# Will this change to a Trainium2 kernel pass its check?

The kernel runs 3 model parts in a row (pe, gru, lumina) on the 8 cores of one Trainium2 chip. It is written with Tile and Bass and kept as a source tree under src/, which a build step joins into one file. The check builds it, runs it in the instruction-level simulator with the race detector on, and compares the outputs with a reference. The source before the change passes.

## The change

~~~diff
--- a/src/pe/attention.py
+++ b/src/pe/attention.py
@@ -4,10 +4,12 @@
 PIECES = ((0, 640), (640, 640))
 BANKS_MAX, BANKS_SCORE, BANKS_OUT = (0, 2), (4, 5), (6, 7)
 JOBS = [(j, h) for j in range(len(CHUNKS)) for h in range(2)]
+LEAD = 3
+LATER = (1, 2, 3)
 class State:
     def __init__(self):
         self.max_ring, self.score_ring = softmax.Pass(BANKS_MAX), softmax.Pass(BANKS_SCORE)
-        self.rows, self.weighed, self.logs, self.divided = {}, {}, {}, {}
+        self.rows, self.scored, self.weighed, self.logs, self.inverse, self.divided = {}, {}, {}, {}, {}, {}
 def max_units(k, s, job):
     sb, nc = k.sb, k.nc
     j, h = job
@@ -22,27 +24,22 @@
         mark = k.dve.mark(nc.vector.reduce_max(out=m, in_=sb.pe_m2[:, h, 0:tiles], axis=AXIS.X))
         s.rows[job] = softmax.max_rows(k, m, mark, tiles, s.max_ring, sb.pe_qa[64:65, h, t0 : t0 + n])
     return [lambda t=t, i=i: unit(t, i) for t in range(tiles) for i in range(2)] + [finish]
-def weigh(k, s, job, beside):
-    sb = k.sb
-    j, h = job
+def score(k, s, job, t):
+    sb, (j, h) = k.sb, job
     _, _, t0, n, _, _ = CHUNKS[j]
     probs = (sb.pe_PT0, sb.pe_PT1)[h]
-    out = sb.bank(BANKS_OUT[h])[:, 0:n]
-    scored, beside = {}, list(beside)
-    k.pe.after(k.act, s.rows[job])
-    for t in range(TILES + 2):
-        if t < TILES:
-            free = (k.pe, s.weighed.get((j - 1, h, t)))
-            scored[t] = softmax.score_unit(k, s.score_ring, sb.pe_qa[:, h, t0 : t0 + n], sb.pe_ka[:, h, t * P : (t + 1) * P], n, SCALE, probs[:, t, 0:n], free)
-        if beside:
-            beside.pop(0)()
-        if t >= 2:
-            u = t - 2
-            if u == 0:
-                k.pe.after(k.dve, s.divided.get((j - 1, h)))
-            s.weighed[j, h, u] = softmax.value_unit(k, out, sb.pe_va[:, u, h * P : h * P + P], probs[:, u, 0:n], scored[u], u == 0, u == TILES - 1)
-    for rest in beside:
-        rest()
+    if t == 0:
+        k.pe.after(k.act, s.rows[job])
+    free = (k.pe, s.weighed.get((j - 1, h, t)))
+    s.scored[job, t] = softmax.score_unit(k, s.score_ring, sb.pe_qa[:, h, t0 : t0 + n], sb.pe_ka[:, h, t * P : (t + 1) * P], n, SCALE, probs[:, t, 0:n], free)
+def value(k, s, job, t):
+    sb, (j, h) = k.sb, job
+    n = CHUNKS[j][3]
+    probs = (sb.pe_PT0, sb.pe_PT1)[h]
+    if t == 0:
+        k.pe.after(k.dve, s.divided.get((j - 1, h)))
+        k.pe.after(k.act, s.logs.get((j - 1, h)))
+    s.weighed[j, h, t] = softmax.value_unit(k, sb.bank(BANKS_OUT[h])[:, 0:n], sb.pe_va[:, t, h * P : h * P + P], probs[:, t, 0:n], s.scored[job, t], t == 0, t == TILES - 1)
 def log_sums(k, s, job):
     j, h = job
     n = CHUNKS[j][3]
@@ -50,22 +47,22 @@
     k.act.after(k.pe, s.weighed[j, h, TILES - 1])
     k.act.after(k.dve, s.divided.get((j - 1, 1)))
     s.logs[job] = k.act.mark(softmax.log(k, k.sb.pe_ln[mine, 0:n], k.sb.bank(BANKS_OUT[h])[sums, 0:n]))
+def invert(k, s, j):
+    n = CHUNKS[j][3]
+    for h in range(2):
+        k.act.after(k.act, s.logs[j, h])
+    s.inverse[j] = k.act.mark(softmax.inverse(k, k.sb.pe_rl[:, 0:n], k.sb.pe_ln[:, 0:n]))
 def divide(k, s, j):
     sb, nc = k.sb, k.nc
     _, _, _, n, each, own = CHUNKS[j]
+    k.dve.after(k.act, s.inverse[j])
     for h in range(2):
-        k.act.after(k.act, s.logs[j, h])
-    inverse = k.act.mark(softmax.inverse(k, sb.pe_rl[:, 0:n], sb.pe_ln[:, 0:n]))
-    def scale():
-        k.dve.after(k.act, inverse)
-        for h in range(2):
-            mine = softmax.halves(h == 1)[0]
-            src = sb.bank(BANKS_OUT[h])[mine, 0:n].rearrange("p (c w) -> p c w", w=each)
-            rec = sb.pe_rl[mine, 0:n].rearrange("p (c w) -> p c w", w=each)
-            s.divided[j, h] = k.dve.mark(nc.vector.tensor_mul(sb.pe_mix[mine, :, own : own + each], src, rec))
-        k.pool.after(k.dve, s.divided[j, 1])
-        k.x.scatter(f"mix{j}", sb.pe_mixall[:, :, own : own + each], sb.pe_mix[:, :, own : own + each])
-    return scale
+        mine = softmax.halves(h == 1)[0]
+        src = sb.bank(BANKS_OUT[h])[mine, 0:n].rearrange("p (c w) -> p c w", w=each)
+        rec = sb.pe_rl[mine, 0:n].rearrange("p (c w) -> p c w", w=each)
+        s.divided[j, h] = k.dve.mark(nc.vector.tensor_mul(sb.pe_mix[mine, :, own : own + each], src, rec))
+    k.pool.after(k.dve, s.divided[j, 1])
+    k.x.scatter(f"mix{j}", sb.pe_mixall[:, :, own : own + each], sb.pe_mix[:, :, own : own + each])
 def run(k, p):
     s = State()
     last = len(CHUNKS) - 1
@@ -75,18 +72,25 @@
     k.pe.after(k.dve, p.values[last])
     k.pe.after(k.pool, p.blank)
     tables.use(k, tables.ATTENTION)
-    for unit in max_units(k, s, JOBS[0]):
-        unit()
-    scale = None
-    for i, job in enumerate(JOBS):
-        beside = max_units(k, s, JOBS[i + 1]) if i + 1 < len(JOBS) else []
-        if scale:
-            beside.insert(min(2, len(beside)), scale)
-            scale = None
-        weigh(k, s, job, beside)
-        log_sums(k, s, job)
-        if job[1] == 1:
-            scale = divide(k, s, job[0])
-    scale()
+    maxes = [call for job in JOBS for call in max_units(k, s, job)]
+    units = [(job, t) for job in JOBS for t in range(TILES)]
+    later = {}
+    for _ in range(9 + LEAD):
+        maxes.pop(0)()
+    for i in range(len(units) + 2 + LATER[-1]):
+        if i < len(units):
+            score(k, s, *units[i])
+        if maxes:
+            maxes.pop(0)()
+        if 2 <= i < len(units) + 2:
+            job, t = units[i - 2]
+            value(k, s, job, t)
+            if t == TILES - 1:
+                later.setdefault(i + LATER[0], []).append(lambda job=job: log_sums(k, s, job))
+                if job[1] == 1:
+                    later.setdefault(i + LATER[1], []).append(lambda j=job[0]: invert(k, s, j))
+                    later.setdefault(i + LATER[2], []).append(lambda j=job[0]: divide(k, s, j))
+        for call in later.pop(i, ()):
+            call()
     return s
 
~~~

## Review

The diff replaces the per-job weigh loop by one flat loop over score, max and value units, with LEAD and LATER offsets. How are the banks, max units and finish function defined in the unchanged file, before the change?

~~~text
$ cat -n src/pe/attention.py | sed -n '1,80p'
1	from src.common import softmax, tables
2	from src.common.names import AXIS, P
3	from src.pe.config import CHUNKS, SCALE, TILES
4	PIECES = ((0, 640), (640, 640))
5	BANKS_MAX, BANKS_SCORE, BANKS_OUT = (0, 2), (4, 5), (6, 7)
6	JOBS = [(j, h) for j in range(len(CHUNKS)) for h in range(2)]
7	class State:
8	    def __init__(self):
9	        self.max_ring, self.score_ring = softmax.Pass(BANKS_MAX), softmax.Pass(BANKS_SCORE)
10	        self.rows, self.weighed, self.logs, self.divided = {}, {}, {}, {}
11	def max_units(k, s, job):
12	    sb, nc = k.sb, k.nc
13	    j, h = job
14	    _, _, t0, n, _, _ = CHUNKS[j]
15	    tiles = n // P
16	    def unit(t, i):
17	        k0, width = PIECES[i]
18	        softmax.max_unit(k, s.max_ring, sb.pe_qa[:, h, t0 + t * P : t0 + (t + 1) * P], sb.pe_ka[:, h], k0, width, sb.pe_m2[:, h, t, i : i + 1])
19	    def finish():
20	        m = sb.pe_m1[:, h, 0:tiles]
21	        k.dve.after(*s.max_ring.read[s.max_ring.count - 1])
22	        mark = k.dve.mark(nc.vector.reduce_max(out=m, in_=sb.pe_m2[:, h, 0:tiles], axis=AXIS.X))
23	        s.rows[job] = softmax.max_rows(k, m, mark, tiles, s.max_ring, sb.pe_qa[64:65, h, t0 : t0 + n])
24	    return [lambda t=t, i=i: unit(t, i) for t in range(tiles) for i in range(2)] + [finish]
25	def weigh(k, s, job, beside):
26	    sb = k.sb
27	    j, h = job
28	    _, _, t0, n, _, _ = CHUNKS[j]
29	    probs = (sb.pe_PT0, sb.pe_PT1)[h]
30	    out = sb.bank(BANKS_OUT[h])[:, 0:n]
31	    scored, beside = {}, list(beside)
32	    k.pe.after(k.act, s.rows[job])
33	    for t in range(TILES + 2):
34	        if t < TILES:
35	            free = (k.pe, s.weighed.get((j - 1, h, t)))
36	            scored[t] = softmax.score_unit(k, s.score_ring, sb.pe_qa[:, h, t0 : t0 + n], sb.pe_ka[:, h, t * P : (t + 1) * P], n, SCALE, probs[:, t, 0:n], free)
37	        if beside:
38	            beside.pop(0)()
39	        if t >= 2:
40	            u = t - 2
41	            if u == 0:
42	                k.pe.after(k.dve, s.divided.get((j - 1, h)))
43	            s.weighed[j, h, u] = softmax.value_unit(k, out, sb.pe_va[:, u, h * P : h * P + P], probs[:, u, 0:n], scored[u], u == 0, u == TILES - 1)
44	    for rest in beside:
45	        rest()
46	def log_sums(k, s, job):
47	    j, h = job
48	    n = CHUNKS[j][3]
49	    mine, sums = softmax.halves(h == 1)
50	    k.act.after(k.pe, s.weighed[j, h, TILES - 1])
51	    k.act.after(k.dve, s.divided.get((j - 1, 1)))
52	    s.logs[job] = k.act.mark(softmax.log(k, k.sb.pe_ln[mine, 0:n], k.sb.bank(BANKS_OUT[h])[sums, 0:n]))
53	def divide(k, s, j):
54	    sb, nc = k.sb, k.nc
55	    _, _, _, n, each, own = CHUNKS[j]
56	    for h in range(2):
57	        k.act.after(k.act, s.logs[j, h])
58	    inverse = k.act.mark(softmax.inverse(k, sb.pe_rl[:, 0:n], sb.pe_ln[:, 0:n]))
59	    def scale():
60	        k.dve.after(k.act, inverse)
61	        for h in range(2):
62	            mine = softmax.halves(h == 1)[0]
63	            src = sb.bank(BANKS_OUT[h])[mine, 0:n].rearrange("p (c w) -> p c w", w=each)
64	            rec = sb.pe_rl[mine, 0:n].rearrange("p (c w) -> p c w", w=each)
65	            s.divided[j, h] = k.dve.mark(nc.vector.tensor_mul(sb.pe_mix[mine, :, own : own + each], src, rec))
66	        k.pool.after(k.dve, s.divided[j, 1])
67	        k.x.scatter(f"mix{j}", sb.pe_mixall[:, :, own : own + each], sb.pe_mix[:, :, own : own + each])
68	    return scale
69	def run(k, p):
70	    s = State()
71	    last = len(CHUNKS) - 1
72	    for i in range(len(CHUNKS)):
73	        for which in range(2):
74	            k.pe.after(p.turns[i, which].adder, p.turns[i, which].done)
75	    k.pe.after(k.dve, p.values[last])
76	    k.pe.after(k.pool, p.blank)
77	    tables.use(k, tables.ATTENTION)
78	    for unit in max_units(k, s, JOBS[0]):
79	        unit()
80	    scale = None
~~~

The removed lines of the diff show that scale sat third in beside, so it ran at t=2 just before the value unit with u=0 asked for divided[j-1, h]. The diff puts divide three steps after the last value of head 1, while the next chunk's first value comes one step after. src/pe/attention.py does not show what after does with a missing mark and how the softmax helpers place their waits. Where are after, mark, Pass, max_unit, score_unit, value_unit and max_rows defined in src?

~~~text
$ grep -rnE 'def (after|mark|max_unit|max_rows|score_unit|value_unit|log|inverse|halves|use|scatter|bank)\b|class ' src
src/main.py:11:class Kern:
src/pe/norm.py:5:class Norm:
src/pe/layer.py:10:class Loads:
src/pe/project.py:29:class Chunks:
src/pe/attention.py:7:class State:
src/gru/layer.py:16:class Entry:
src/gru/steps.py:7:class Steps:
src/common/arena.py:16:class Arena:
src/common/arena.py:31:    def bank(self, first, count=1):
src/common/lines.py:1:class Line:
src/common/lines.py:7:    def mark(self, inst):
src/common/lines.py:15:    def after(self, line, value):
src/common/lines.py:19:class Batch:
src/common/stream.py:2:class Stream:
src/common/tables.py:5:def use(k, name):
src/common/results.py:2:class Rows:
src/common/rope.py:2:class Tables:
src/common/rope.py:21:class Turn:
src/common/exchange.py:1:class Exchange:
src/common/exchange.py:16:    def scatter(self, key, dst, src, behind=None):
src/common/softmax.py:2:class Pass:
src/common/softmax.py:11:def max_unit(k, ring, q, keys, k0, n, out):
src/common/softmax.py:21:def max_rows(k, m, mark, count, ring, q_row):
src/common/softmax.py:32:def score_unit(k, ring, q, keys, n, scale, probs, probs_free):
src/common/softmax.py:41:def value_unit(k, out, values, probs, probs_mark, first, last):
src/common/softmax.py:44:def halves(odd):
src/common/softmax.py:46:def log(k, out, sums):
src/common/softmax.py:48:def inverse(k, out, logs):
src/build.py:43:class Module:
src/build.py:112:            self.edit(n.lineno, line.index(n.name.encode(), line.index(b"class " if isinstance(n, ast.ClassDef) else b"def ", n.col_offset) + 4), n.name, self.prefix + n.name)
src/lumina/layer.py:11:class Beside:
~~~

The grep put mark and after in src/common/lines.py and the unit helpers in src/common/softmax.py. What do after and mark do, in particular with a value of None?

~~~text
$ cat -n src/common/lines.py | sed -n '1,40p'
1	class Line:
2	    def __init__(self, tc, engine, name):
3	        self.e, self.name = engine, name
4	        self.sem = tc.alloc_semaphore(f"line_{name}")
5	        self.n = 0
6	        self.seen = {}
7	    def mark(self, inst):
8	        inst.then_inc(self.sem, 1)
9	        self.n += 1
10	        return self.n
11	    def chain(self, inst):
12	        value = self.mark(inst)
13	        self.after(self, value)
14	        return value
15	    def after(self, line, value):
16	        if value and self.seen.get(line.name, 0) < value:
17	            self.e.wait_ge(line.sem, value)
18	            self.seen[line.name] = value
19	class Batch:
20	    def __init__(self, tc, name):
21	        self.name, self.sem, self.n = name, tc.alloc_semaphore(f"batch_{name}"), 0
22	    def load(self, engine, out, in_):
23	        engine.dma_start(out=out, in_=in_).then_inc(self.sem, 16)
24	        self.n += 16
25	        return self
26	    def done(self, line):
27	        if line.seen.get(self.name, 0) < self.n:
28	            line.e.wait_ge(self.sem, self.n)
29	            line.seen[self.name] = self.n
~~~

after skips a None value (lines.py 15-16). The grep listed the helpers of src/common/softmax.py at lines 2 to 48. The waits inside them decide the order around the score and max banks. Which marks do score_unit, value_unit, max_unit and max_rows wait on, and what engine does each use?

~~~text
$ cat -n src/common/softmax.py | sed -n '1,60p'
1	from src.common.names import ACT, AXIS, P
2	class Pass:
3	    def __init__(self, banks):
4	        self.banks, self.count, self.written, self.read = banks, 0, {}, {}
5	    def take(self, k):
6	        u = self.count
7	        self.count += 1
8	        if u >= len(self.banks):
9	            k.pe.after(*self.read[u - len(self.banks)])
10	        return u, self.banks[u % len(self.banks)]
11	def max_unit(k, ring, q, keys, k0, n, out):
12	    nc = k.nc
13	    u, bank = ring.take(k)
14	    ps = k.sb.bank(bank, 2)
15	    for at in range(0, n, 512):
16	        m = min(512, n - at)
17	        inst = nc.tensor.matmul(ps[:, at : at + m], lhsT=q, rhs=keys[:, k0 + at : k0 + at + m], start=True, stop=True)
18	    ring.written[u] = k.pe.mark(inst)
19	    k.dve.after(k.pe, ring.written[u])
20	    ring.read[u] = (k.dve, k.dve.mark(nc.vector.reduce_max(out=out, in_=ps[:, 0:n], axis=AXIS.X)))
21	def max_rows(k, m, mark, count, ring, q_row):
22	    nc = k.nc
23	    u, bank = ring.take(k)
24	    ps = k.sb.bank(bank)[64:65, 0 : count * P]
25	    k.pe.after(k.dve, mark)
26	    for i in range(count):
27	        inst = nc.tensor.matmul(ps[:, i * P : (i + 1) * P], lhsT=m[:, i : i + 1], rhs=k.sb.k_minus[:, :], start=True, stop=True)
28	    ring.written[u] = k.pe.mark(inst)
29	    k.act.after(k.pe, ring.written[u])
30	    ring.read[u] = (k.act, k.act.mark(nc.scalar.copy(q_row, ps)))
31	    return ring.read[u][1]
32	def score_unit(k, ring, q, keys, n, scale, probs, probs_free):
33	    nc = k.nc
34	    u, bank = ring.take(k)
35	    ps = k.sb.bank(bank)[:, 0:n]
36	    ring.written[u] = k.pe.mark(nc.tensor.matmul(ps, lhsT=keys, rhs=q, start=True, stop=True))
37	    k.act.after(k.pe, ring.written[u])
38	    k.act.after(*probs_free)
39	    ring.read[u] = (k.act, k.act.mark(nc.scalar.activation(out=probs, in_=ps, func=ACT.Exp, scale=scale)))
40	    return ring.read[u][1]
41	def value_unit(k, out, values, probs, probs_mark, first, last):
42	    k.pe.after(k.act, probs_mark)
43	    return k.pe.mark(k.nc.tensor.matmul(out, lhsT=values, rhs=probs, start=first, stop=last))
44	def halves(odd):
45	    return (slice(64, 128), slice(0, 64)) if odd else (slice(0, 64), slice(64, 128))
46	def log(k, out, sums):
47	    return k.nc.scalar.activation(out=out, in_=sums, func=ACT.Ln)
48	def inverse(k, out, logs):
49	    return k.nc.scalar.activation(out=out, in_=logs, func=ACT.Exp, scale=-1.0)
~~~

The helpers show PE waits on reads of the ring two units back, on probs marks and, in max_rows, on the DVE mark of the row maxima. attention.py line 3 imports CHUNKS and TILES from src/pe/config.py, and the length of each job in the flat loop depends on TILES. What does the file set?

~~~text
$ cat -n src/pe/config.py | sed -n '1,30p'
1	from src.common.names import CORES, P
2	TOKENS, WIDTH, HIDDEN = 1280, 1024, 4096
3	KC = WIDTH // P
4	HEAD = 64
5	TILES = TOKENS // P
6	OWN = TOKENS // CORES
7	SLOTS = 16
8	EPS = 1e-5
9	SCALE = 0.125
10	CHUNKS = ((0, 4, 0, 512, 64, 0), (4, 4, 512, 512, 64, 64), (8, 2, 1024, 256, 32, 128))
11	def columns(ap, chunk):
12	    _, blocks, at, n, _, _ = chunk
13	    return ap[:, at : at + n].rearrange("p (c i b) -> p i c b", c=CORES, i=blocks)
~~~

The config lines gave three CHUNKS with 512, 512 and 256 columns and TOKENS 1280, so TILES is 1280 / P. They left P as an imported name, so the number of tiles in a job is not printed yet. It fixes the step of each value and divide. What do names.py and the other files of src/common set P and CORES to?

~~~text
$ grep -rnE '(^|[ ,])(P|CORES)(, [A-Z]+)* = ' src
src/common/names.py:6:CORES = 8
src/common/names.py:7:P = 128
~~~

names.py gives P 128 so TILES is 10, and with 10 tiles per job value(1,0,0) runs at i=22 while divide(0) runs at i=24, so its wait on divided is lost. Hazards: bank 6 overwritten before divide; pe_m1, pe_m2 and row 64 under LEAD; probs reuse; pe_ln and pe_rl reuse. Only lines of Line order accesses to bank 6, as far as printed. The docs may say what the check reports for unordered PSUM accesses. Which docs pages speak of races or of PSUM accumulation?

~~~text
$ grep -rnE '[Rr]ace|accumulat' docs
(library or docs, not printed)
~~~

How Tile treats these accesses is open. Where does src use critical sections or scheduling?

~~~text
$ grep -rnE 'tile_critical|critical|whole\(|manual_schedule|schedule' src
src/main.py:1:from src import schedule
src/main.py:35:    schedule.run(k)
src/common/arena.py:28:    def whole(self, names):
src/common/sections.py:3:    return k.tc.tile_critical(name=name)
src/common/sections.py:8:    done = {(fin, len(lines)): [*k.sb.whole(uses), *(b[:, :, :] for b in buffers)]}
src/common/sections.py:9:    with k.tc.tile_critical(name=name, done=done):
~~~

Bank 6 stays open; what are the sections of sections.py lines 3-9?

~~~text
$ cat -n src/common/sections.py | sed -n '1,40p'
1	from contextlib import contextmanager
2	def trunk(k, name):
3	    return k.tc.tile_critical(name=name)
4	@contextmanager
5	def passage(k, name, uses, buffers=()):
6	    fin = k.tc.alloc_semaphore(f"fin_{name}")
7	    lines = (k.pe, k.act, k.dve, k.pool, k.sp)
8	    done = {(fin, len(lines)): [*k.sb.whole(uses), *(b[:, :, :] for b in buffers)]}
9	    with k.tc.tile_critical(name=name, done=done):
10	        yield
11	        for line in lines:
12	            line.after(line, line.n)
13	            line.e.nop().then_inc(fin, 1)
~~~

sections.py shows that trunk is a tile_critical. Does the Tile page say whether a critical section adds synchronisation between its own instructions?

~~~text
$ grep -rnE '[Cc]ritical' docs/trainium-docs/programming-models/02-tile.md
(library or docs, not printed)
~~~

02-tile.md line 118 says that between the instructions of one section Tile inserts no waits. Does src/schedule.py put pe.run inside trunk or passage?

~~~text
$ cat -n src/schedule.py | sed -n '1,40p'
1	from src.common.results import Rows
2	from src.common.sections import passage, trunk
3	from src.gru import layer as gru
4	from src.lumina import enter, plan
5	from src.lumina import layer as lumina
6	from src.pe import layer as pe
7	from src.pe import mlp
8	def run(k):
9	    sb = k.sb
10	    y0, y1, y2 = Rows(k, "y0", 160, 1024), Rows(k, "y1", 96, 768), Rows(k, "y2", 32, 1536)
11	    with trunk(k, "trunk"):
12	        y, entry = pe.run(k)
13	        lumina.prefetch_late(k)
14	        beside = lumina.Beside(k)
15	        def rows_of_y0():
16	            wide, narrow = mlp.rows(k, y)
17	            y0.send(k, 0, 128, sb.pe_y0n[:, 0], (k.act, wide))
18	            y0.send(k, 128, 32, sb.pe_y0n[0:32, 1], (k.dve, narrow))
19	            return (k.act, wide), (k.dve, narrow)
20	        g, late, early = gru.run(k, entry, beside.calls(rows_of_y0))
21	        x = enter.norm_and_send(k, g, late, y0.pieces[-1])
22	        y1.send(k, 64, 32, sb.g_y1[0:32, 1], (k.act, late))
23	        y0.arrived(k, k.sp)
24	    y0.store(k, k.outs[0], 10, 0)
25	    with passage(k, "heads", plan.HEADS_USE, (y1.buf,)):
26	        lumina.heads(k, early, beside.angles, x, y1)
27	        y1.arrived(k, k.sp)
28	    y1.store(k, k.outs[1], 6, 0)
29	    with passage(k, "tail", plan.TAIL_USE, (y2.buf,)):
30	        rows = lumina.tail(k, x)
31	        y2.send(k, 0, 32, sb.l_yn[:, :], (k.act, rows))
32	        k.x.departed(k.pool, k.x.sent)
33	        y2.arrived(k, k.sp)
34	    y2.store(k, k.outs[2], 2, 0)
~~~

schedule.py lines 11-12 put pe.run inside trunk, a critical section, so bank 6 has just the waits written in src. Line 42's wait is lost: value(1,0,0) runs at i=22, divide(0) at i=24, and lines.py 16 skips None. The check is to show whether PE on bank 6 races with the DVE divide.

## Verdict

1. The change flattens the six jobs of 10 tiles and delays log_sums, invert and divide by 1, 2 and 3 steps.
2. Before: scale was third in beside, so divided[0, 0] was set before value(1,0,0) waited on it (old lines 37-42).
3. Now: the last value of (0,1) is at i=21, value(1,0,0) at i=22, divide(0) at i=24. divided.get((0,0)) is None, and Line.after skips it. The added wait on logs[0,0] covers ACT's log, not the DVE read. For chunk 1 the steps are 42 and 44.
4. Other orders: ACT's score at i=23 precedes invert, so divide follows value(1,0,0). DVE's max reduce at i=24 puts divide also after value(1,0,1). Values t=2 to 4 (i=24 to 26) stay unordered with it: PE's ring waits there reach at most the reduce of i=24, issued before divide. PE writes bank 6 while DVE reads it. Tile inserts no waits between trunk's own instructions.
5. Closed: bank 7 (value(1,1,0) at i=32, after 24); probs by weighed; pe_ln and pe_rl by log_sums' wait on divided[j-1, 1], set at i=24 before i=32; row maxima: 12 + 10q calls, at most all 46, precede job q, needing 9, 18, 27, 36, 41, 46. Emitted waits name earlier marks, so a deadlock is unlikely.
6. The bank 6 race weighs most and should fire; divide would also read wrong values for head 0 of chunk 0.

Forecast: data race.

## The check

~~~text
tile_stack_pe_gru_lumina.py: 44 modules, 1706 lines
E   concourse.bass_interp.WorkerRaceCondition: Worker process crashed during simulation: 1 (exit code 1), 2 (exit code 1), 3 (exit code 1), 4 (exit code 1), 5 (exit code 1), 6 (exit code 1), 7 (exit code 1), 8 (exit code 1)
E   Worker 1 raised bass_rust.PsumBankConflict: PSUM bank conflict (core 0): DVE READ(psum_banks) and the earlier PE WRITE(psum_banks) both use PSUM bank 6, partitions 0-31, and nothing orders them: the earlier instruction is PE instruction #419 and engine DVE is only synchronized with PE instructions through #414. Two engines may not access one 2048-byte PSUM bank within the same 32-partition quadrant at the same time, reads included and whether or not their bytes overlap (here partitions 0-127 on PE and 0-63 on DVE): the bank is one single-ported RAM per partition and the hardware does not arbitrate. On trn2 the NEFF runs to completion and NRT reports TRAINIUM_NC_ERROR_TYPE_PSUM_COLLISION (NRT_EXEC_COMPLETED_WITH_ERR, code 1004), a colliding read can return corrupted data and a colliding Activation or DVE write is mostly dropped; measured for every pairing of a PE write, an Activation read or write and a DVE read or write in one block, clean across quadrants and across banks. Order the two with a semaphore wait, or put them on different banks. (neuron-cc's scheduler fences such pai
E   Prior Instruction I-1252 :  PE Matmult out=[dt.float32@psum_banks_set+3072:[[4096, 128], [1, 512]]] in=[dt.bfloat16@timed_kernel/pe_PT0_137_set+1536:[[5120, 128], [1, 512]], dt.bfloat16@timed_kernel/pe_va_130_set+768:[[2560, 128], [1, 128]]] start_tensor_calc=False stop_tensor_calc=False tile_size=(128, 128) tile_position=(0, 0)  update:S[line_pe]++1 layer=timed_kernel
E   Current Instruction I-1239 : DVE TensorTensor wait:S[line_act]>=56 out=[dt.bfloat16@timed_kernel/pe_mix_143_set:[[1280, 64], [160, 8], [1, 64]]] in=[dt.float32@psum_banks_set+3072:[[4096, 64], [1, 512]], dt.float32@timed_kernel/pe_rl_142_set:[[512, 64], [1, 512]]] op=AluOpType.mult  update:S[line_dve]++1 layer=timed_kernel
E   Prior WRITE AP: PhysicalAccessPattern(ap=[[4096, 128], [1, 512]], offset=3072, dtype=dt.float32, dynamic_ap_info=None, memref='psum_banks', memsetref='psum_banks_set', shape_register=None, bass_ap=None)
E   Current READ AP: PhysicalAccessPattern(ap=[[4096, 64], [1, 512]], offset=3072, dtype=dt.float32, dynamic_ap_info=None, memref='psum_banks', memsetref='psum_banks_set', shape_register=None, bass_ap=None)
E   Prior Instruction Traceback:
E     File "test_sim_stack_pe_gru_lumina.py", line 1161, in test_tile_stack_pe_gru_lumina
E       _rtest()
E     File "test_sim_stack_pe_gru_lumina.py", line 867, in test_tile_stack_pe_gru_lumina
E       _ret = tile_stack_pe_gru_lumina_kernel(tc, ins, outs)
E     File "src/main.py:35, in tile_stack_pe_gru_lumina_kernel
E       schedule__run(k)
E     File "src/schedule.py:12, in schedule__run
E       y, entry = pe_layer__run(k)
E     File "src/pe/layer.py:41, in pe_layer__run
E       s = pe_attention__run(k, projected)
E     File "src/pe/attention.py:87, in pe_attention__run
E       pe_attention__value(k, s, job, t)
E     File "src/pe/attention.py:42, in pe_attention__value
E       s.weighed[j, h, t] = common_softmax__value_unit(k, sb.bank(pe_attention__BANKS_OUT[h])[:, 0:n], sb.pe_va[:, t, h * common_names__P : h * common_names__P + common_names__P], probs[:, t, 0:n], s.scored[job, t], t == 0, t == pe_config__TILES - 1)
E     File "src/common/softmax.py:43, in common_softmax__value_unit
E       return k.pe.mark(k.nc.tensor.matmul(out, lhsT=values, rhs=probs, start=first, stop=last))
E   Current Instruction Traceback:
E     File "test_sim_stack_pe_gru_lumina.py", line 1161, in test_tile_stack_pe_gru_lumina
E       _rtest()
E     File "test_sim_stack_pe_gru_lumina.py", line 867, in test_tile_stack_pe_gru_lumina
E       _ret = tile_stack_pe_gru_lumina_kernel(tc, ins, outs)
E     File "src/main.py:35, in tile_stack_pe_gru_lumina_kernel
E       schedule__run(k)
E     File "src/schedule.py:12, in schedule__run
E       y, entry = pe_layer__run(k)
E     File "src/pe/layer.py:41, in pe_layer__run
E       s = pe_attention__run(k, projected)
E     File "src/pe/attention.py:94, in pe_attention__run
E       call()
E     File "src/pe/attention.py:92, in <lambda>
E       later.setdefault(i + pe_attention__LATER[2], []).append(lambda j=job[0]: pe_attention__divide(k, s, j))
E     File "src/pe/attention.py:63, in pe_attention__divide
E       s.divided[j, h] = k.dve.mark(nc.vector.tensor_mul(sb.pe_mix[mine, :, own : own + each], src, rec))
E   (The other workers' errors are in this exception's `raised`, and on stderr.)
1 failed
~~~

## Finding the cause

The check answered with PsumBankConflict on bank 6: the DVE multiply of divide is synchronized with PE through #414, and PE #419 is a value matmul of pe_PT0 into that bank. How do the lines up to the flat loop stand in the file now, to place a longer lag for head 0?

~~~text
$ cat -n src/pe/attention.py | sed -n '1,80p'
1	from src.common import softmax, tables
2	from src.common.names import AXIS, P
3	from src.pe.config import CHUNKS, SCALE, TILES
4	PIECES = ((0, 640), (640, 640))
5	BANKS_MAX, BANKS_SCORE, BANKS_OUT = (0, 2), (4, 5), (6, 7)
6	JOBS = [(j, h) for j in range(len(CHUNKS)) for h in range(2)]
7	LEAD = 3
8	LATER = (1, 2, 3)
9	class State:
10	    def __init__(self):
11	        self.max_ring, self.score_ring = softmax.Pass(BANKS_MAX), softmax.Pass(BANKS_SCORE)
12	        self.rows, self.scored, self.weighed, self.logs, self.inverse, self.divided = {}, {}, {}, {}, {}, {}
13	def max_units(k, s, job):
14	    sb, nc = k.sb, k.nc
15	    j, h = job
16	    _, _, t0, n, _, _ = CHUNKS[j]
17	    tiles = n // P
18	    def unit(t, i):
19	        k0, width = PIECES[i]
20	        softmax.max_unit(k, s.max_ring, sb.pe_qa[:, h, t0 + t * P : t0 + (t + 1) * P], sb.pe_ka[:, h], k0, width, sb.pe_m2[:, h, t, i : i + 1])
21	    def finish():
22	        m = sb.pe_m1[:, h, 0:tiles]
23	        k.dve.after(*s.max_ring.read[s.max_ring.count - 1])
24	        mark = k.dve.mark(nc.vector.reduce_max(out=m, in_=sb.pe_m2[:, h, 0:tiles], axis=AXIS.X))
25	        s.rows[job] = softmax.max_rows(k, m, mark, tiles, s.max_ring, sb.pe_qa[64:65, h, t0 : t0 + n])
26	    return [lambda t=t, i=i: unit(t, i) for t in range(tiles) for i in range(2)] + [finish]
27	def score(k, s, job, t):
28	    sb, (j, h) = k.sb, job
29	    _, _, t0, n, _, _ = CHUNKS[j]
30	    probs = (sb.pe_PT0, sb.pe_PT1)[h]
31	    if t == 0:
32	        k.pe.after(k.act, s.rows[job])
33	    free = (k.pe, s.weighed.get((j - 1, h, t)))
34	    s.scored[job, t] = softmax.score_unit(k, s.score_ring, sb.pe_qa[:, h, t0 : t0 + n], sb.pe_ka[:, h, t * P : (t + 1) * P], n, SCALE, probs[:, t, 0:n], free)
35	def value(k, s, job, t):
36	    sb, (j, h) = k.sb, job
37	    n = CHUNKS[j][3]
38	    probs = (sb.pe_PT0, sb.pe_PT1)[h]
39	    if t == 0:
40	        k.pe.after(k.dve, s.divided.get((j - 1, h)))
41	        k.pe.after(k.act, s.logs.get((j - 1, h)))
42	    s.weighed[j, h, t] = softmax.value_unit(k, sb.bank(BANKS_OUT[h])[:, 0:n], sb.pe_va[:, t, h * P : h * P + P], probs[:, t, 0:n], s.scored[job, t], t == 0, t == TILES - 1)
43	def log_sums(k, s, job):
44	    j, h = job
45	    n = CHUNKS[j][3]
46	    mine, sums = softmax.halves(h == 1)
47	    k.act.after(k.pe, s.weighed[j, h, TILES - 1])
48	    k.act.after(k.dve, s.divided.get((j - 1, 1)))
49	    s.logs[job] = k.act.mark(softmax.log(k, k.sb.pe_ln[mine, 0:n], k.sb.bank(BANKS_OUT[h])[sums, 0:n]))
50	def invert(k, s, j):
51	    n = CHUNKS[j][3]
52	    for h in range(2):
53	        k.act.after(k.act, s.logs[j, h])
54	    s.inverse[j] = k.act.mark(softmax.inverse(k, k.sb.pe_rl[:, 0:n], k.sb.pe_ln[:, 0:n]))
55	def divide(k, s, j):
56	    sb, nc = k.sb, k.nc
57	    _, _, _, n, each, own = CHUNKS[j]
58	    k.dve.after(k.act, s.inverse[j])
59	    for h in range(2):
60	        mine = softmax.halves(h == 1)[0]
61	        src = sb.bank(BANKS_OUT[h])[mine, 0:n].rearrange("p (c w) -> p c w", w=each)
62	        rec = sb.pe_rl[mine, 0:n].rearrange("p (c w) -> p c w", w=each)
63	        s.divided[j, h] = k.dve.mark(nc.vector.tensor_mul(sb.pe_mix[mine, :, own : own + each], src, rec))
64	    k.pool.after(k.dve, s.divided[j, 1])
65	    k.x.scatter(f"mix{j}", sb.pe_mixall[:, :, own : own + each], sb.pe_mix[:, :, own : own + each])
66	def run(k, p):
67	    s = State()
68	    last = len(CHUNKS) - 1
69	    for i in range(len(CHUNKS)):
70	        for which in range(2):
71	            k.pe.after(p.turns[i, which].adder, p.turns[i, which].done)
72	    k.pe.after(k.dve, p.values[last])
73	    k.pe.after(k.pool, p.blank)
74	    tables.use(k, tables.ATTENTION)
75	    maxes = [call for job in JOBS for call in max_units(k, s, job)]
76	    units = [(job, t) for job in JOBS for t in range(TILES)]
77	    later = {}
78	    for _ in range(9 + LEAD):
79	        maxes.pop(0)()
80	    for i in range(len(units) + 2 + LATER[-1]):
~~~

The file prints up to line 80; line 40 reads divided before divide at i=24 sets it. A lag of 5 for head 0 puts value(1,0,0) at i=25. Which banks do the neighbours in src take, given that values now run later?

~~~text
$ grep -rnE 'BANK_SPARE|BANKS?(_[A-Z]+)? = |BANKS_[A-Z]+, |bank\([0-9]' src
src/pe/first.py:25:    norm.turn(k, n, 0, (0, 1), project.BANK_SPARE, 10)
src/pe/first.py:33:            norm.turn(k, n, t - 1, (0, 1), project.BANK_SPARE, IDLE.get(t - 1, 0))
src/pe/output.py:4:BANKS = (0, 1, 2, 3)
src/pe/output.py:5:BANKS_NORM = (4, 5)
src/pe/output.py:48:        sb.k_eps[:, 0:1], BANKS_NORM, sb.pe_h2[:, :, :], lambda i: vectors.col(k, "pe_g_m", i), lambda i: vectors.col(k, "pe_b_m", i), idle,
src/pe/layer.py:39:    k.cols = vectors.turn(k, loads.late, project.BANK_SPARE)
src/pe/mlp.py:6:BANKS = (0, 1, 2, 3, 6, 7, 4, 5)
src/pe/mlp.py:7:BANKS_ROWS = (4, 7)
src/pe/project.py:4:BANK_Q, BANK_K, BANKS_TURN, BANK_V, BANK_SPARE = 2, 3, (4, 5), 6, 7
src/pe/attention.py:5:BANKS_MAX, BANKS_SCORE, BANKS_OUT = (0, 2), (4, 5), (6, 7)
src/gru/state.py:3:BANK_A, BANK_B = 5, 6
src/gru/steps.py:5:BANKS_A, BANKS_B, BANK_SPARE = (0, 1), (2, 3), 7
src/gru/steps.py:89:            warm(k, BANK_SPARE, 9)
src/common/arena.py:3:BANK = 512
src/lumina/output.py:6:BANKS, BANK_SUM, BANKS_NORM, BANK_SPARE = (0, 1, 2, 6), 7, (3, 4), 5
src/lumina/output.py:25:    warm(k, BANK_SPARE, 20)
src/lumina/output.py:38:        KC, OWN, WIDTH, sb.k_eps[:, 1:2], BANKS_NORM, sb.l_h2[:, :, :], lambda i: sb.l_g2[:, i : i + 1], lambda i: mod.vector(k, SHIFT_M, i),
src/lumina/output.py:39:        lambda i: warm(k, BANK_SPARE, (4, 6)[i]),
src/lumina/output.py:44:    warm(k, BANK_SPARE, 16)
src/lumina/layer.py:4:BANK_SPARE = 7
src/lumina/layer.py:24:    warm(k, BANK_SPARE, 8)
src/lumina/mlp.py:4:BANKS_GATE, BANKS_UP, BANKS_DOWN, BANK_SUM, BANK_ROWS = (0, 2), (1, 6), (3, 4, 5, 7), 0, 1
src/lumina/project.py:4:BANKS_MEAN, BANKS_V = (3, 4, 5), (6, 7)
src/lumina/mod.py:4:BANK = 7
src/lumina/enter.py:6:BANK_X, BANK_N, BANKS_ANGLES = 5, 6, (4, 7)
src/lumina/attention.py:4:BANKS_MAX, BANK_ROWS, BANKS_SCORE, BANKS_OUT = (3, 4, 5), (6, 7), (0, 1, 2), (3, 4, 5)
~~~

The lines of src/pe/attention.py after 80 are unprinted; they hold the body of the flat loop with the value block. Do these lines match the diff exactly, so that the block with i - 2 can be replaced?

~~~text
$ cat -n src/pe/attention.py | sed -n '75,96p'
75	    maxes = [call for job in JOBS for call in max_units(k, s, job)]
76	    units = [(job, t) for job in JOBS for t in range(TILES)]
77	    later = {}
78	    for _ in range(9 + LEAD):
79	        maxes.pop(0)()
80	    for i in range(len(units) + 2 + LATER[-1]):
81	        if i < len(units):
82	            score(k, s, *units[i])
83	        if maxes:
84	            maxes.pop(0)()
85	        if 2 <= i < len(units) + 2:
86	            job, t = units[i - 2]
87	            value(k, s, job, t)
88	            if t == TILES - 1:
89	                later.setdefault(i + LATER[0], []).append(lambda job=job: log_sums(k, s, job))
90	                if job[1] == 1:
91	                    later.setdefault(i + LATER[1], []).append(lambda j=job[0]: invert(k, s, j))
92	                    later.setdefault(i + LATER[2], []).append(lambda j=job[0]: divide(k, s, j))
93	        for call in later.pop(i, ()):
94	            call()
95	    return s
~~~

Lines 75-95 match the diff, and vectors.turn uses BANK_SPARE, bank 7 by project.py line 4, before run. The first value of head 1 writes bank 7. Which engine reads bank 7 in vectors.turn, and under which waits?

~~~text
$ grep -rnE 'k\.(pe|dve|act|pool)\.|sb\.bank|nc\.(vector|scalar|gpsimd|tensor)\.|def ' src/common/vectors.py
28:def col(k, name, i=0, count=1):
32:def rows_of(ap):
35:def load_early(k, batch):
41:def load_late(k, batch):
49:def turn(k, batch, bank):
52:    ps = sb.bank_bf(bank)[:, 0:n]
54:    k.act.after(k.pe, k.pe.mark(nc.tensor.transpose(ps, sb.v_rows[0:n, :], sb.k_ident[0:n, 0:n])))
55:    k.pool.after(k.act, k.act.mark(nc.scalar.copy(sb.v_cols[:, 0:n], ps)))
56:    nc.gpsimd.tensor_mul(sb.v_bols[:, :], col(k, "pe_b_o", 0, 8), col(k, "pe_ls_a", 0, 8))
57:    return k.pool.chain(nc.gpsimd.tensor_mul(sb.v_bdls[:, :], col(k, "pe_b_down", 0, 8), col(k, "pe_ls_m", 0, 8)))
~~~

Line 4 of src/lumina/mod.py sets BANK 7, and its columns runs after divided[2, 1]. Which waits do condition and columns in src/lumina/mod.py set, and do they touch bank 7?

~~~text
$ grep -rnE 'k\.(pe|dve|act|pool)\.|bank\(|nc\.(vector|scalar|gpsimd|tensor)\.|def ' src/lumina/mod.py
5:def vector(k, which, c=0, count=1):
8:def condition(k, cols):
11:    k.act.after(*cols)
12:    k.pool.after(*cols)
13:    k.pool.after(k.act, k.act.mark(nc.scalar.activation(out=sb.l_th[:, :], in_=cond, func=ACT.Tanh, scale=0.5)))
14:    k.pool.chain(nc.gpsimd.tensor_mul(sb.l_c0[:, :], sb.l_th[:, :], cond))
15:    k.pool.chain(nc.gpsimd.tensor_add(sb.l_c0[:, :], sb.l_c0[:, :], cond))
16:    return k.pool.mark(nc.gpsimd.tensor_scalar_mul(sb.l_silu[:, :], sb.l_c0[:, :], 0.5))
17:def chunk(k, j, silu):
20:    k.pe.after(k.pool, silu)
23:        inst = nc.tensor.matmul(sb.bank(BANK)[:, j : j + 1], lhsT=w[:, c, at * P : (at + 1) * P], rhs=sb.l_silu[:, c : c + 1], start=(c == 0), stop=(c == KC - 1))
25:def columns(k, silu, first, count):
28:    return k.pe.mark(inst)
29:def send(k, mark):
31:    k.dve.after(k.pe, mark)
32:    k.pool.after(k.dve, k.dve.mark(nc.vector.tensor_add(sb.l_modown[:, :], sb.bank(BANK)[:, 0:9], vectors.col(k, "lumina_b_mod", 0, 9))))
34:def gains(k):
37:    nc.vector.tensor_scalar_add(sb.l_g1[:, :], vector(k, GAIN_A, 0, KC), 1.0)
38:    return k.dve.mark(nc.vector.tensor_scalar_add(sb.l_g2[:, :], vector(k, GAIN_M, 0, KC), 1.0))
~~~

vectors.py lines 54-55 show bank 7's reader before run is ACT's copy, and ACT's scores follow it; mod.py's columns comes after divided[2, 1]. Bank 6 remains. Does a lag of 5 steps for head 0 and 2 for head 1 put every next chunk's first value behind divide?

PsumBankConflict on bank 6: the DVE tensor_mul of divide (line 63) is synchronized with PE through #414, while PE #419 is a value matmul from pe_PT0 (line 42). In the flat loop value(0,1,9) runs at i=21, so LATER[2] = 3 puts divide(0) at i=24. value(1,0,0) runs at i=22 with the lag of 2 in lines 85-86. There line 40 asks for divided[0, 0] before line 63 sets it, gets None, and Line.after skips None. The first value (start=True) then overwrites bank 6 before divide reads it, and some later ones run unordered beside the read. Chunk 1 has the same at i=42 and i=44. The old scale ran before u == 0; the change's line 92 moved it behind.

~~~diff
--- a/src/pe/attention.py
+++ b/src/pe/attention.py
@@ -6,6 +6,7 @@
 JOBS = [(j, h) for j in range(len(CHUNKS)) for h in range(2)]
 LEAD = 3
 LATER = (1, 2, 3)
+LAG = (2 + LATER[-1], 2)
 class State:
     def __init__(self):
         self.max_ring, self.score_ring = softmax.Pass(BANKS_MAX), softmax.Pass(BANKS_SCORE)
@@ -82,8 +83,11 @@
             score(k, s, *units[i])
         if maxes:
             maxes.pop(0)()
-        if 2 <= i < len(units) + 2:
-            job, t = units[i - 2]
+        for h in range(2):
+            u = i - LAG[h]
+            if not 0 <= u < len(units) or units[u][0][1] != h:
+                continue
+            job, t = units[u]
             value(k, s, job, t)
             if t == TILES - 1:
                 later.setdefault(i + LATER[0], []).append(lambda job=job: log_sums(k, s, job))
~~~

Likely passes. Divide(0) and divide(1) stay at i=24 and i=44; value(1,0,0) and value(2,0,0) move to i=25 and i=45, so line 40's wait finds its mark. Head 0's last three values share steps with head 1's first three, in banks 6 and 7. The last step used stays i=64.

~~~text
tile_stack_pe_gru_lumina.py: 44 modules, 1710 lines
Relative error of output 0 in the simulator: 2.944e-03
Relative error of output 1 in the simulator: 3.911e-03
Relative error of output 2 in the simulator: 4.379e-03
1 passed
~~~

The fix was run again with one part left out at a time (lines of the changed kernel):
- src/pe/attention.py:9: needed; without it: E   NameError: name 'LAG' is not defined
- src/pe/attention.py:85: needed; without it: E   concourse.bass_interp.WorkerRaceCondition: Worker process crashed during simulation: 1 (exit code 1), 2 (exit code 1), 3 (exit code 1), 4 (exit code 1), 5 (exit code 1), 6 (exit code 1), 7 (exit c

## Why

In src/pe/attention.py the change puts value(1,0,0) at step i=22 and divide(0) at i=24. The request s.divided.get((0, 0)) therefore gives None, and Line.after in src/common/lines.py issues no wait for it. Some of chunk 1's value matmuls into PSUM bank 6 then run unordered beside divide's DVE tensor_mul reading that bank; the check raised PsumBankConflict between it and a value matmul reading pe_PT0. With head 0's lag raised from 2 to 5, value(1,0,0) came at i=25 and the check passed; with the replacement at line 85 left out, the run ended in WorkerRaceCondition, its detail cut off. Before the change and in the version that passed, divide's mark for head 0 was stored before the next chunk's first value asked for it; in the failing version the request came first.

Read before the verdict: src/pe/attention.py:1-80, src/common/lines.py:1-40, src/common/softmax.py:1-60, src/pe/config.py:1-30, src/common/sections.py:1-40, src/schedule.py:1-40.
